# Will this change to a Trainium2 kernel pass its check?

The kernel runs 3 model parts in a row (starcoder3, gmlpb, pe) on the 8 cores of one Trainium2 chip. It is written with Tile and Bass and kept as a source tree under src/, which a build step joins into one file. The check builds it, runs it in the instruction-level simulator with the race detector on, and compares the outputs with a reference. The source before the change passes.

## The change

~~~diff
--- a/src/gmlpb/features.py
+++ b/src/gmlpb/features.py
@@ -1,14 +1,15 @@
 from src.common.kern import ACT, OP
 from src.common.norm_rows import inverse_root
-from src.common.order import Ring, section
+from src.common.order import section
 from src.common.rows import by_tile, natural
 from src.gmlpb.config import BLOCKS, KT, OWN, P, TILES
 def gates(k, b):
     m = k.mem
     with section(k, f"gm_gates{b}"):
         for t in range(TILES):
+            k.pe.matmul(k.bank(t)[:, 0:OWN], m["ones"][0:1, :], m[f"gm_bg{b}"][:], start=True, stop=False)
+        for t in range(TILES):
             psum = k.bank(t)[:, 0:OWN]
-            k.pe.matmul(psum, m["ones"][0:1, :], m[f"gm_bg{b}"][:], start=True, stop=False)
             for kt in range(KT):
                 h = m[f"gm_h{b}"][:, kt, 2 * t : 2 * t + 2, :].rearrange("q c r -> q (c r)")
                 last = k.pe.matmul(psum, h, m[f"gm_wg{b}"][:, kt, :], start=False, stop=kt == KT - 1)
@@ -64,21 +65,15 @@
     k.over(k.DVE.mark(k.dve.scalar_tensor_tensor(z, psum, gain, c, OP.mult, OP.add)), 4 + i)
     k.DVE.wait_own()
     k.over(k.DVE.mark(k.dve.tensor_tensor(z, z, m[f"gm_u{i}"][:], OP.mult)), f"gm_z{i}")
-def parts(k, b, t, banks):
-    m, bank = k.mem, banks.take(k.PE)
-    psum = k.bank(bank)
-    for i in range(2):
-        last = k.pe.matmul(psum, m[f"gm_z{i}"][:, P * t : P * t + P], m[f"gm_wout{b}{i}"][:], start=i == 0, stop=i == 1)
-    line, copy = ((k.ACT, k.act.copy), (k.DVE, k.dve.tensor_copy))[t % 2]
-    line.wait(k.PE.mark(last))
-    point = line.mark(copy(m[f"gm_part{t}"][:], psum))
-    banks.free(point)
-    k.over(point, f"gm_part{t}")
-    return point
 def output(k, b):
+    m = k.mem
     with section(k, f"gm_output{b}"):
-        banks = Ring(range(4))
-        for t in range(TILES):
-            parts(k, b, t, banks)
-        banks.over(k)
+        for i in range(2):
+            for t in range(TILES):
+                z, w = m[f"gm_z{i}"][:, P * t : P * t + P], m[f"gm_wout{b}{i}"][:]
+                last = k.PE.mark(k.pe.matmul(k.bank(t), z, w, start=i == 0, stop=i == 1))
+                if i:
+                    line, copy = ((k.ACT, k.act.copy), (k.DVE, k.dve.tensor_copy))[t % 2]
+                    line.wait(last)
+                    k.over(line.mark(copy(m[f"gm_part{t}"][:], k.bank(t))), t, f"gm_part{t}")
 
~~~

## Review

The diff moves the bias matmuls of gates ahead of the accumulations and replaces the Ring in output with fixed banks indexed by t. The first question is what src/gmlpb/features.py looks like before the change, and which banks its sections use.

~~~text
$ cat -n src/gmlpb/features.py | sed -n '1,80p'
1	from src.common.kern import ACT, OP
2	from src.common.norm_rows import inverse_root
3	from src.common.order import Ring, section
4	from src.common.rows import by_tile, natural
5	from src.gmlpb.config import BLOCKS, KT, OWN, P, TILES
6	def gates(k, b):
7	    m = k.mem
8	    with section(k, f"gm_gates{b}"):
9	        for t in range(TILES):
10	            psum = k.bank(t)[:, 0:OWN]
11	            k.pe.matmul(psum, m["ones"][0:1, :], m[f"gm_bg{b}"][:], start=True, stop=False)
12	            for kt in range(KT):
13	                h = m[f"gm_h{b}"][:, kt, 2 * t : 2 * t + 2, :].rearrange("q c r -> q (c r)")
14	                last = k.pe.matmul(psum, h, m[f"gm_wg{b}"][:, kt, :], start=False, stop=kt == KT - 1)
15	            k.ACT.wait(k.PE.mark(last))
16	            ready = k.ACT.mark(k.act.activation(m["gm_v"][:, t, :], psum, ACT.Gelu_apprx_tanh))
17	            k.over(ready, t)
18	            k.DVE.wait(ready)
19	            done = k.DVE.mark(k.dve.bn_stats(m["gm_stats"][:, t, :], m["gm_v"][:, t, :]))
20	        k.over(done, "gm_stats")
21	def values(k, b):
22	    m = k.mem
23	    with section(k, f"gm_values{b}"):
24	        for i, (first, size) in enumerate(BLOCKS):
25	            psum = k.bank(4 + i)[0:size, :]
26	            for kt in range(KT):
27	                w, h = m[f"gm_wv{b}"][:, kt, first : first + size], natural(m[f"gm_h{b}"][:, kt, :, :], 0, TILES)
28	                last = k.pe.matmul(by_tile(psum), w, h, start=kt == 0, stop=kt == KT - 1)
29	            k.ACT.wait(k.PE.mark(last))
30	            out, bias = m[f"gm_u{i}"][:], k.vec(f"gm_bv{b}", i)[0:size]
31	            k.over(k.ACT.mark(k.act.activation(out, psum, ACT.Gelu_apprx_tanh, bias=bias, scale=1.0)), 4 + i, f"gm_u{i}")
32	def normalize(k, b):
33	    m, roots = k.mem, []
34	    with section(k, f"gm_normalize{b}"):
35	        mv = m["small"][:, 0 : 2 * TILES].rearrange("p (t s) -> p t s", s=2)
36	        for half in range(2):
37	            tiles = range(2 * half, 2 * half + 2)
38	            for t in tiles:
39	                done = k.DVE.mark(k.dve.bn_aggr(mv[:, t, :], m[f"gm_allstats{b}"][:, :, t, :]))
40	            k.DVE.wait(done)
41	            roots.append(inverse_root(k, mv[:, tiles.start : tiles.stop, 1]))
42	        for half in range(2):
43	            k.DVE.wait(roots[half])
44	            for i in range(2):
45	                t = 2 * half + i
46	                args = mv[:, t, 0:1], mv[:, t, 1:2], OP.subtract, OP.mult
47	                done = k.DVE.mark(k.dve.tensor_scalar(m[f"gm_n{half}"][:, i, :], m["gm_v"][:, t, :], *args))
48	            k.over(done, f"gm_n{half}")
49	def mix(k, b):
50	    m = k.mem
51	    with section(k, f"gm_mix{b}"):
52	        for half in range(2):
53	            for i, (first, size) in enumerate(BLOCKS):
54	                psum = k.bank(4 + i)[0:size, :]
55	                for j in range(2):
56	                    n, w = m[f"gm_n{half}"][:, j, first : first + size], m[f"gm_wposT{b}"][:, 2 * half + j, :]
57	                    last = k.pe.matmul(psum, n, w, start=half + j == 0, stop=half + j == 2)
58	                if half:
59	                    gate(k, b, i, size, psum, k.PE.mark(last))
60	def gate(k, b, i, size, psum, ready):
61	    m = k.mem
62	    k.DVE.wait(ready)
63	    z, c, gain = m[f"gm_z{i}"][:], m[f"gm_c{b}{i}"][:], k.vec(f"gm_gs{b}", i)[0:size]
64	    k.over(k.DVE.mark(k.dve.scalar_tensor_tensor(z, psum, gain, c, OP.mult, OP.add)), 4 + i)
65	    k.DVE.wait_own()
66	    k.over(k.DVE.mark(k.dve.tensor_tensor(z, z, m[f"gm_u{i}"][:], OP.mult)), f"gm_z{i}")
67	def parts(k, b, t, banks):
68	    m, bank = k.mem, banks.take(k.PE)
69	    psum = k.bank(bank)
70	    for i in range(2):
71	        last = k.pe.matmul(psum, m[f"gm_z{i}"][:, P * t : P * t + P], m[f"gm_wout{b}{i}"][:], start=i == 0, stop=i == 1)
72	    line, copy = ((k.ACT, k.act.copy), (k.DVE, k.dve.tensor_copy))[t % 2]
73	    line.wait(k.PE.mark(last))
74	    point = line.mark(copy(m[f"gm_part{t}"][:], psum))
75	    banks.free(point)
76	    k.over(point, f"gm_part{t}")
77	    return point
78	def output(k, b):
79	    with section(k, f"gm_output{b}"):
80	        banks = Ring(range(4))
~~~

The file shows gates on banks 0 to TILES-1, values and mix on 4+i, and output taking banks from a Ring of four. This look asks what Ring, section and over do.

~~~text
$ cat -n src/common/order.py | sed -n '1,80p'
1	from contextlib import contextmanager
2	class Line:
3	    def __init__(self, k, engine, name):
4	        self.k, self.engine, self.count = k, engine, 0
5	        self.sem = k.tc.alloc_semaphore(name)
6	    def mark(self, instruction):
7	        instruction.then_inc(self.sem, 1)
8	        self.count += 1
9	        return self, self.count, self.k.section_id
10	    def wait(self, *points):
11	        for point in points:
12	            if isinstance(point, list):
13	                self.wait(*point)
14	            elif point and point[2] == self.k.section_id:
15	                self.engine.wait_ge(point[0].sem, point[1])
16	    def wait_own(self):
17	        self.engine.wait_ge(self.sem, self.count)
18	class Ring:
19	    def __init__(self, buffers):
20	        self.buffers, self.credit, self.turn, self.at = list(buffers), [None] * len(buffers), 0, 0
21	    def take(self, writer):
22	        self.at = self.turn % len(self.buffers)
23	        self.turn += 1
24	        writer.wait(self.credit[self.at])
25	        return self.buffers[self.at]
26	    def free(self, points, at=None):
27	        self.credit[self.at if at is None else at] = points
28	    def over(self, k):
29	        for name, points in zip(self.buffers, self.credit):
30	            if points:
31	                k.over(points, name)
32	@contextmanager
33	def section(k, name):
34	    k.section_id += 1
35	    for line in k.lines:
36	        line.count = 0
37	    k.touched, k.listed, done = {}, {}, {}
38	    with k.tc.tile_critical(name=name, done=done):
39	        yield
40	        for name, tensor in k.touched.items():
41	            points = k.listed.get(name) or [(line, line.count) for line in k.lines if line.count]
42	            for point in points:
43	                done.setdefault((point[0].sem, point[1]), []).append(tensor[:])
44	        for line in k.lines:
45	            if line.count:
46	                done.setdefault((line.sem, line.count), [])
47	    k.touched = k.listed = None
~~~

A section resets the count of each Line to 0 and hands bank and tensor release points through done; wait skips points of other sections. Hazards: interleaved accumulation across banks, PE marks doubled in each output section, and release points for banks. The value of TILES and OWN is open. Where does src name these and the tensors of gates and output?

~~~text
$ grep -rnE 'gm_part|gm_z|gm_wout|gm_bg|gm_wg|gm_h|features|gm_v\b|\"ones\"|TILES =|OWN =|KT =|BLOCKS =|^P =|^P, ' src
src/starcoder3/config.py:1:P = 128
src/starcoder3/config.py:5:KT = WIDTH // P
src/starcoder3/config.py:6:TILES, WINDOW_TILES = 5, 4
src/starcoder3/config.py:7:UP_BLOCKS = HIDDEN // CORES // P
src/starcoder3/kv.py:9:        k.pe.matmul(psum, m["ones"][0:1, 0:ROWS], m["sc_bias_kv"][:], start=True, stop=False)
src/pe/owned.py:38:    assert KT == 8
src/pe/config.py:1:P = 128
src/pe/config.py:3:KT, TILES = WIDTH // P, TOKENS // P
src/pe/config.py:7:UP_BLOCKS = HIDDEN // CORES // P
src/schedule.py:18:GAPS = {"upA": 0, "low": 3, "gm_norm": 1, "gm_h": 3, "gm_stats": 2, "gm_parts": 2}
src/common/setup.py:5:NAMES = (("ident", 128), ("ones", 128), ("causal", 128), ("window", 128), ("half_turn", 128), ("pair_turn", 128), ("wide", 256), ("pick", 256))
src/common/setup.py:22:        k.pool.memset(m["ones"][:], 1.0)
src/common/rows.py:2:P, OWN = 128, 16
src/gmlpb/config.py:1:P = 128
src/gmlpb/config.py:3:ROWS, TILES = 64, 4
src/gmlpb/config.py:4:KT = WIDTH // P
src/gmlpb/config.py:5:OWN = HALF // CORES
src/gmlpb/config.py:6:BLOCKS = ((0, 128), (128, 64))
src/gmlpb/layer.py:5:from src.gmlpb import features, loads, positions, rows
src/gmlpb/layer.py:19:    return [m[f"gm_h{b}"][:], m[f"gm_allstats{b}"][:]] + [m[f"gm_recv{b}{t}"][:] for t in range(TILES)]
src/gmlpb/layer.py:25:    meet.gather(m[f"gm_h{b}"][:], m["gm_h_own"][:], "R q b t -> S q b R t")
src/gmlpb/layer.py:27:    k.rest.fill("gm_h")
src/gmlpb/layer.py:30:    features.gates(k, b)
src/gmlpb/layer.py:34:    features.values(k, b)
src/gmlpb/layer.py:38:    features.normalize(k, b)
src/gmlpb/layer.py:39:    features.mix(k, b)
src/gmlpb/layer.py:40:    features.output(k, b)
src/gmlpb/layer.py:42:        meet.scatter_rows(m[f"gm_recv{b}{t}"][:], m[f"gm_part{t}"][:])
src/gmlpb/layer.py:43:    k.rest.fill("gm_parts")
src/gmlpb/rows.py:18:        k.over(turn_rows(k, m["gm_h_own"], n, range(KT), ready, gain, bias, turns), "gm_h_own")
src/gmlpb/plan.py:9:        at(f"gm_wg{b}", [128, KT, OWN], BF16, slot, ("sc_upA", last))
src/gmlpb/plan.py:11:        at(f"gm_wout{b}0", [128, 512], BF16, slot + 3072, ("sc_upA", last))
src/gmlpb/plan.py:12:        at(f"gm_wout{b}1", [64, 512], BF16, slot + 4096, ("sc_upA", last))
src/gmlpb/plan.py:19:        at(f"gm_bg{b}", [1, OWN], BF16, end + 1024 + 384 * b, ("start", "gm_1"))
src/gmlpb/plan.py:25:    at("gm_h0", [128, KT, 8, ROWS], BF16, low, ("gm_0", "gm_1"))
src/gmlpb/plan.py:26:    at("gm_h1", [128, KT, 8, ROWS], BF16, RD + 25600, ("gm_0", "gm_1"))
src/gmlpb/plan.py:27:    at("gm_v", [128, TILES, OWN], BF16, low + 4096, ("gm_0", "gm_1"))
src/gmlpb/plan.py:32:    at("gm_z0", [128, 512], BF16, low + 9216, ("gm_0", "gm_1"))
src/gmlpb/plan.py:33:    at("gm_z1", [64, 512], BF16, low + 10240, ("gm_0", "gm_1"))
src/gmlpb/plan.py:39:    at("gm_h_own", [128, KT, ROWS], BF16, high + 3072, ("gm_0", "gm_1"))
(57 lines in all)
~~~

TILES is 4 for gmlpb. The grep showed that src/gmlpb/layer.py calls gates, values, normalize, mix and output, with k.rest.fill before gates and after output. This look asks what runs between these sections and how gm_part is handed to the collective.

~~~text
$ cat -n src/gmlpb/layer.py | sed -n '1,60p'
1	from src.common.exchange import meeting
2	from src.common.order import section
3	from src.common.root import Output
4	from src.common.setup import turn_vectors
5	from src.gmlpb import features, loads, positions, rows
6	from src.gmlpb.config import ROWS, TILES
7	from src.pe import enter
8	from src.pe import layer as pe_layer
9	from src.pe.config import SCALE
10	def vectors(k):
11	    with section(k, "gm_vectors"):
12	        turn_vectors(k, 1, 5, scaled=[("pe_b_q", SCALE)])
13	def weights(k):
14	    for b in range(2):
15	        k.stream.send(loads.w_in(k, b) + loads.w_out(k, b) + [loads.positions(k, b)])
16	    k.stream.send(loads.late_biases(k))
17	def buffers(k, b):
18	    m = k.mem
19	    return [m[f"gm_h{b}"][:], m[f"gm_allstats{b}"][:]] + [m[f"gm_recv{b}{t}"][:] for t in range(TILES)]
20	def block(k, b, x, meet, late):
21	    m = k.mem
22	    rows.stats(k, b, x)
23	    k.rest.fill("gm_norm")
24	    rows.turn(k, b, x)
25	    meet.gather(m[f"gm_h{b}"][:], m["gm_h_own"][:], "R q b t -> S q b R t")
26	    rows.add_bias(k, b, x)
27	    k.rest.fill("gm_h")
28	    if b == 0:
29	        positions.constants(k, 1)
30	    features.gates(k, b)
31	    stats, all_ = m["gm_stats"][:].rearrange("p t s -> p (t s)"), m[f"gm_allstats{b}"][:]
32	    meet.gather(all_.rearrange("p c t s -> p c (t s)"), stats, "R p f -> S p R f")
33	    late()
34	    features.values(k, b)
35	    if b:
36	        enter.tables(k)
37	    k.rest.fill("gm_stats")
38	    features.normalize(k, b)
39	    features.mix(k, b)
40	    features.output(k, b)
41	    for t in range(TILES):
42	        meet.scatter_rows(m[f"gm_recv{b}{t}"][:], m[f"gm_part{t}"][:])
43	    k.rest.fill("gm_parts")
44	def run(k):
45	    m = k.mem
46	    low = Output(k, "y0_low", lambda t: m["sc_y0"][16 * t : 16 * t + 16, :], 512, k.outs[0][:, 0:512], range(5))
47	    outs = buffers(k, 0) + buffers(k, 1) + k.rest.buffers(range(3)) + [low.all[:]]
48	    with meeting(k, outs) as meet:
49	        block(k, 0, lambda: m["sc_y0"][0:ROWS, :], meet, lambda: low.send(meet))
50	        pe_layer.early_loads(k)
51	        rows.collect(k, 0, "gm_x")
52	        block(k, 1, lambda: m["gm_x"][:], meet, lambda: k.rest.send(meet, range(3)))
53	    return low
~~~

The grep showed a GAPS table at line 18 of src/schedule.py with gm_h, gm_stats and gm_parts. This look asks what the table gives and how the program runs.

~~~text
$ cat -n src/schedule.py | sed -n '1,80p'
1	from src.common import setup
2	from src.common.stream import Stream
3	from src.common.vectors import Vectors
4	from src.gmlpb import layer as gm_layer
5	from src.gmlpb import plan as gm_plan
6	from src.pe import layer as pe_layer
7	from src.pe import plan as pe_plan
8	from src.starcoder3 import layer, plan
9	from src.starcoder3.rest import Rest
10	def run(k):
11	    places = plan.place(k, setup.place(k, plan.S))
12	    gm_plan.place(k, places)
13	    pe_plan.place(k, places)
14	    k.vec = Vectors(k)
15	    k.stream, k.side_stream = Stream(k, "sp", k.sp, 12), Stream(k, "act", k.act, 5)
16	    with k.tc.manual_schedule():
17	        program(k)
18	GAPS = {"upA": 0, "low": 3, "gm_norm": 1, "gm_h": 3, "gm_stats": 2, "gm_parts": 2}
19	GAPS |= {"pe_norm": 1, "pe_h": 5, "pe_qkv": 2, "pe_parts": 1, "pe_h2": 4}
20	def program(k):
21	    k.rest = Rest(k, GAPS)
22	    setup.matrices(k)
23	    layer.first_loads(k)
24	    layer.queries(k)
25	    layer.attention(k)
26	    layer.mlp(k)
27	    low = gm_layer.run(k)
28	    pe_layer.run(k, [low])
~~~

The program runs in a manual schedule, and a section hands its release points through done. Which docs pages describe tile_critical and done?

~~~text
$ grep -rnE 'tile_critical|done=' docs
(library or docs, not printed)
~~~

Which lines in src use banks or Ring, so that other users of banks 0 to 3 are known?

~~~text
$ grep -rnE 'bank\(|bank16\(|next_bank|k\.ring|Ring\(|banks\b.*=|\.turn\b' src
src/starcoder3/layer.py:58:        parts = Parts(k, Ring([6, 7]), ("act",))
src/starcoder3/layer.py:83:        sums = Ring([6, 7])
src/starcoder3/layer.py:90:        parts = Parts(k, Ring([4, 5, 6]))
src/starcoder3/kv.py:8:        psum = k.bank(PSUM)[0:ROWS, :]
src/starcoder3/q.py:7:    out, first = by_tile(k.bank(bank)[:, 0 : c.size]), sum(GROUPS[:g])
src/starcoder3/q.py:21:        raws, banks = Ring([f"sc_raw{i}" for i in range(3)]), Ring([6, 7])
src/starcoder3/q.py:30:                ready, psum = group(k, pair, 3), k.bank(bank)[:, 0 : c.size]
src/starcoder3/rest.py:9:        self.k, self.gaps, self.made, self.sent, self.summed, self.turn = k, gaps, 0, 0, 0, 0
src/starcoder3/rest.py:17:        self.turn += 1
src/starcoder3/rest.py:18:        with section(k, f"sc_rest{self.turn}"):
src/starcoder3/rest.py:19:            parts = Parts(k, Ring([6, 7]), ("act",))
src/starcoder3/rest.py:36:            banks = Ring([6, 7])
src/starcoder3/rest.py:44:        return [lambda banks, i=i: down.high_rows(self.k, (A, B)[i // PIECES], 1 + i % PIECES, banks) for i in steps]
src/starcoder3/up.py:6:    m, psum = k.mem, k.bank(b)[:, 0 : chunk.size]
src/starcoder3/attend.py:17:        out=lambda: k.bank(bank)[:, P * head : P * head + P],
src/starcoder3/attend.py:28:        weights, turned = Ring([f"sc_p{i}" for i in range(3)]), Ring([f"sc_pT{i}" for i in range(3)])
src/starcoder3/attend.py:29:        self.att = Attention(k, Ring([0, 1]), weights, turned, Ring([2, 3]), k.mem["small"])
src/starcoder3/attend.py:30:        self.banks = Ring([5, 6, 7])
src/starcoder3/attend.py:42:        psum = self.k.bank(OUT)[:, 0 : P * HEADS].rearrange("q (h t) -> q h t", h=HEADS)
src/starcoder3/ln1.py:13:        n, banks, first = m["sc_n"], Ring(range(4)), 0
src/starcoder3/ln1.py:18:            point = turn_rows(k, own, view, range(first, first + blocks), scaled, gain, bias, banks, on_act=g in (1, 3))
src/starcoder3/ln1.py:35:            view = k.bank16(4 + i)[:, 0:TOKENS].rearrange("d (j p) -> d j p", p=P)
src/starcoder3/residual.py:33:        points.append(turn_rows(k, piece, view, blocks, ready, gain, bias, banks, i == 1))
src/starcoder3/residual.py:36:    name, banks = chunk.name, Ring(free)
src/pe/layer.py:44:            sums, turns = Ring([0, 1]), Ring([2, 3])
src/pe/layer.py:55:            banks, parts = Ring([0, 1, 2, 3]), Parts(k, Ring([4, 5, 6, 7]))
src/pe/layer.py:65:                k.over(owned.collect_piece(k, 1, j, m[f"pe_y{j}"][:], Ring([j])), f"pe_y{j}")
src/pe/mlp.py:8:        psum = k.bank(bank)[:, 0:TOKENS]
src/pe/enter.py:15:        n, banks = m["pe_n"][:].rearrange("r (k p) -> r k p", p=P), Ring([0, 1])
src/pe/enter.py:19:            points.append(turn_rows(k, own, n, range(4), ready, *shifted, banks, on_act=half == 1))
src/pe/attend.py:16:        out=lambda: k.bank(bank)[dims, 0:P],
src/pe/attend.py:22:    weights, turned = Ring([f"pe_p{i}" for i in range(3)]), Ring([f"pe_pT{i}" for i in range(3)])
src/pe/attend.py:23:    att, banks = Attention(k, Ring([0, 1]), weights, turned, Ring([2, 3]), m["small"]), Ring([5, 6, 7])
src/pe/attend.py:34:        return m["pe_mix"][:, P * t : P * t + P], k.bank(OUT)[:, 0:P]
src/pe/qkv.py:9:    out = k.bank(which)[:, 0:TOKENS]
src/pe/qkv.py:17:        raws, banks = Ring([f"pe_raw{i}" for i in range(3)]), Ring([3, 4])
src/common/flip.py:4:    view = k.bank16(bank)[:, 0 : n * width].rearrange("p (n w) -> p n w", w=width)
src/common/flip.py:16:def turn_rows(k, own, n, blocks, ready, gain, bias, banks, on_act=False):
src/common/parts.py:2:    def __init__(self, k, banks, engines=("act", "dve")):
src/common/parts.py:3:        self.k, self.banks, self.turn, self.last = k, banks, 0, {}
(83 lines in all)
~~~

Docs point to lines 118 to 160 of programming-models/02-tile.md for sections with done; the src list of bank users was cut at 40 of 83 lines, so it is not complete. Rest in src/starcoder3/rest.py opens sections with Ring([6, 7]). What does an engine wait for at entry of a done section, and what does a key cover?

~~~text
$ cat -n docs/trainium-docs/programming-models/02-tile.md | sed -n '116,170p'
(library or docs, not printed)
~~~

The gates marks are unchanged and output now marks eight matmuls. This look asks for the rule on start and stop flags and on the accumulation groups of PSUM banks in the docs.

~~~text
$ grep -rnE 'start=|accumulation group|start flag|stop=|zero region' docs
(library or docs, not printed)
~~~

Each bias and accumulation group has its own bank, and the docs keep what a start clears inside the one bank of its output, so the interleaving is legal there; Rest uses banks 6 and 7. Hazard left: banks 1 to 3 are now written before gm_h is awaited. Which sections in src/starcoder3/layer.py used banks 0 to 3?

~~~text
$ cat -n src/starcoder3/layer.py | sed -n '35,114p'
35	    k.stream.send([loads.w_o(k, h) for h in range(3)] + [loads.w_up(k, g) for g in range(4)])
36	    other_vectors(k)
37	    for c in (A, B):
38	        residual.add_bias(k, c, "b_o")
39	    q.run(k)
40	def attention(k):
41	    m, woven = k.mem, attend.Woven(k)
42	    outs = [m[f"sc_recv{t}"][:] for t in range(TILES)] + [m[f"sc_h2{c.name}{half}"][:] for c in (A, B) for half in range(2)]
43	    with meeting(k, outs) as meet:
44	        woven.run("sc_att0", 11)
45	        attend.send(k, meet, [0, 1])
46	        def sum_piece(mixed, j):
47	            residual.collect_piece(k, A, j, woven.banks)
48	        woven.run("sc_att1", 2)
49	        woven.extra = [lambda mixed, j=j: sum_piece(mixed, j) for j in range(COLS)]
50	        woven.parts.evacuate_by(("act",))
51	        woven.run("sc_att2", 1)
52	        attend.send(k, meet, [2])
53	        k.stream.hold(["sc_recv2"])
54	        k.stream.send([loads.w_down(k, b) for b in range(3)])
55	        woven.run("sc_att3", 2)
56	        residual.norm(k, A)
57	        woven.run("sc_att4", 1)
58	        parts = Parts(k, Ring([6, 7]), ("act",))
59	        def last_pieces(half):
60	            attend.project(k, parts, TILES - 1, half)
61	            parts.banks.over(k)
62	        residual.turn_and_send(k, A, meet, [1, 2, 3], last_pieces)
63	        with section(k, "sc_att5"):
64	            for j in range(2, COLS):
65	                attend.project(k, parts, TILES - 1, j)
66	            parts.banks.over(k)
67	        attend.send(k, meet, range(3, TILES))
68	        residual.add_bias(k, A, "b_down")
69	        gm_layer.vectors(k)
70	        up.blocks(k, A, 0)
71	        sum_b(k)
72	        up.blocks(k, A, 1, range(3))
73	        residual.turn_and_send(k, B, meet, [0, 1, 6, 7])
74	        up.blocks(k, A, 1, range(3, UP_BLOCKS))
75	        residual.add_bias(k, B, "b_down")
76	    k.stream.hold(["sc_recv4"])
77	    k.stream.send([loads.w_down(k, b) for b in range(3, UP_BLOCKS)])
78	    gm_layer.weights(k)
79	    for b in range(2):
80	        gm_positions.permute(k, b)
81	def sum_b(k):
82	    with section(k, "sc_sumB"):
83	        sums = Ring([6, 7])
84	        for j in range(COLS):
85	            residual.collect_piece(k, B, j, sums)
86	        sums.over(k)
87	    residual.norm(k, B)
88	def low_columns(k, tiles, meet):
89	    with section(k, f"sc_low{tiles[0]}"):
90	        parts = Parts(k, Ring([4, 5, 6]))
91	        for t in tiles:
92	            down.group(k, parts, t, 0)
93	        parts.banks.over(k)
94	    down.send(k, meet, "low", tiles)
95	def mlp(k):
96	    m = k.mem
97	    with meeting(k, [m[f"sc_low_recv{t}"][:] for t in range(TILES)]) as meet:
98	        low_columns(k, A.tiles, meet)
99	        for b in range(2):
100	            gm_positions.transpose(k, b)
101	        k.rest.fill("upA")
102	        gm_positions.constants(k, 0)
103	        for half in range(2):
104	            up.blocks(k, B, half)
105	        low_columns(k, B.tiles, meet)
106	        k.rest.fill("low")
107	    with section(k, "sc_low"):
108	        k.over(down.low_rows(k, 3), 3, "sc_y0")
~~~

The grep of bank users showed src/starcoder3/up.py line 6 with k.bank(b). This look asks which banks the up products hold and at which point they are released.

~~~text
$ cat -n src/starcoder3/up.py | sed -n '1,40p'
1	from src.common.kern import ACT
2	from src.common.order import section
3	from src.common.rows import by_tile, natural
4	from src.starcoder3.config import HALF, KT, P, UP_BLOCKS
5	def half_block(k, chunk, half, b):
6	    m, psum = k.mem, k.bank(b)[:, 0 : chunk.size]
7	    for i in range(HALF):
8	        kt, h = HALF * half + i, m[f"sc_h2{chunk.name}{half}"]
9	        w = m[f"sc_wup{kt // 6}"][:, kt % 6, P * b : P * b + P]
10	        product = k.pe.matmul(by_tile(psum), w, natural(h[:, :, i, :], 0, chunk.n), start=kt == 0, stop=kt == KT - 1)
11	    product = k.PE.mark(product)
12	    if half:
13	        k.ACT.wait(product)
14	        hid = m[f"sc_hid{chunk.name}"][:, b, :]
15	        done = k.ACT.mark(k.act.activation(hid, psum, ACT.Gelu_apprx_tanh, bias=k.vec("sc_b_up", b), scale=1.0))
16	        k.over(done, b)
17	    return product
18	def blocks(k, chunk, half, which=range(UP_BLOCKS)):
19	    with section(k, f"sc_up{chunk.name}{half}{which.start}"):
20	        for b in which:
21	            half_block(k, chunk, half, b)
~~~

The section sc_low at line 108 lists bank 3 at the point that down.low_rows returns; up lists its last reader. Does low_rows return a point that covers the last read of bank 3?

~~~text
$ cat -n src/starcoder3/down.py | sed -n '1,60p'
1	from src.common.collect import add_parts, shifted
2	from src.common.kern import OP
3	from src.starcoder3.config import A, B, CHUNKS, COLS, P, ROWS, UP_BLOCKS
4	def group(k, parts, t, j, ready=None):
5	    m, chunk = k.mem, A if t < B.first else B
6	    hid, at = m[f"sc_hid{chunk.name}"], P * (t - chunk.first)
7	    pairs = [(hid[:, b, at : at + P], m[f"sc_wdown{b}"][:, 512 * j : 512 * j + 512]) for b in range(UP_BLOCKS)]
8	    if j == 0:
9	        parts.group(f"sc_low_part{t}", m[f"sc_low_part{t}"][:], pairs, ready)
10	    else:
11	        out = m[f"sc_high_part{t}"][:, 512 * (j - 1) : 512 * j]
12	        parts.group(f"sc_high_part{t}", out, pairs, ready)
13	def send(k, meet, which, tiles):
14	    for t in tiles:
15	        meet.scatter_rows(k.mem[f"sc_{which}_recv{t}"][:], k.mem[f"sc_{which}_part{t}"][:])
16	def low_rows(k, bank):
17	    m, cols = k.mem, slice(0, 512)
18	    received = [m[f"sc_low_recv{t}"][:] for t in range(5)]
19	    residual = [(shifted(k, c.rows, 16 * c.first, ROWS), m[f"sc_x1{c.name}"][:, cols]) for c in CHUNKS]
20	    psum, summed = add_parts(k, bank, received, ROWS, residual)
21	    k.DVE.wait(summed)
22	    return k.DVE.mark(k.dve.tensor_copy(m["sc_y0"][:], psum))
23	def high_rows(k, chunk, j, banks):
24	    m, rows, cols, bank = k.mem, chunk.rows, slice(512 * j, 512 * j + 512), banks.take(k.PE)
25	    x1 = m[f"sc_x1{chunk.name}"]
26	    received = [m[f"sc_high_recv{t}"][:, 512 * (j - 1) : 512 * j] for t in chunk.tiles]
27	    psum, summed = add_parts(k, bank, received, rows, [])
28	    k.DVE.wait(summed)
29	    point = k.DVE.mark(k.dve.tensor_tensor(x1[:, cols], psum, x1[:, cols], OP.add))
30	    banks.free(point)
31	    return point
32	assert COLS == 6
~~~

low_rows returns the mark of its copy out of bank 3, and line 108 lists that, so bank 3 is closed. Will the check accept the interleaved groups?

## Verdict

1. The change issues all four bias matmuls of gates first, and output runs gm_z0 for every tile before gm_z1, with fixed banks t and a PE mark on each matmul.
2. Accumulation groups: four groups are open at once, each in bank t of its own; the docs keep what a start clears inside the one bank of its output, so no start clears another group. Both chains keep start and stop.
3. Ring guarded reuse of a bank inside output. TILES is 4, so four turns on four banks never reused one.
4. Counts: the copy of tile t waits for the mark of its own gm_z1 matmul, PE count 5+t. Lines reset per section, and Tile raises the body's waits on a listed semaphore by what it counted before the section, so increments of earlier sections do not reach it.
5. Release: bank t and gm_part{t} are listed at that copy's point; operands without a listing use the final counts.
6. Weightiest: banks 1 to 3 are written before gm_h or gm_z1 is awaited. Where later code depends on a section's use of a listed tensor, Tile has it wait for the listed point; up lists its activation, low_rows its copy (bank 3), gates its activation, output its copies. Rest uses banks 6 and 7. These are earlier work in a manual order, so no cycle is visible.

Forecast: passes.

## The check

~~~text
tile_stack_starcoder3_gmlpb_pe.py: 50 modules, 1789 lines
Relative error of output 0 in the simulator: 5.283e-03
Relative error of output 1 in the simulator: 7.853e-03
Relative error of output 2 in the simulator: 8.303e-03
1 passed
~~~

## What the pass rests on

The check passed, with relative errors of 5.283e-03, 7.853e-03 and 8.303e-03, so the interleaved groups are accepted. The safety of the new order in output rests most on one bank per tile. Does the simulator stop, and with which message, when tiles t and t+2 share a bank while both groups are open?

In output of src/gmlpb/features.py the gm_z0 matmuls of all four tiles come before any gm_z1 matmul, so four accumulation groups are open together. A bank of its own for each tile keeps the start of one group from touching another. With bank t % 2, tile 2 starts in bank 0 while the group of tile 0 is still open, as its stop comes with gm_z1. The docs on PSUM say that the simulator's group check raises on such a start in the same bank and partition quadrants, unless the matmul opts out of the check.

~~~diff
--- a/src/gmlpb/features.py
+++ b/src/gmlpb/features.py
@@ -71,9 +71,9 @@
         for i in range(2):
             for t in range(TILES):
                 z, w = m[f"gm_z{i}"][:, P * t : P * t + P], m[f"gm_wout{b}{i}"][:]
-                last = k.PE.mark(k.pe.matmul(k.bank(t), z, w, start=i == 0, stop=i == 1))
+                last = k.PE.mark(k.pe.matmul(k.bank(t % 2), z, w, start=i == 0, stop=i == 1))
                 if i:
                     line, copy = ((k.ACT, k.act.copy), (k.DVE, k.dve.tensor_copy))[t % 2]
                     line.wait(last)
-                    k.over(line.mark(copy(m[f"gm_part{t}"][:], k.bank(t))), t, f"gm_part{t}")
+                    k.over(line.mark(copy(m[f"gm_part{t}"][:], k.bank(t % 2))), t % 2, f"gm_part{t}")
 
~~~

The build should succeed and the simulator should stop at the gm_z0 matmul of tile 2 in gm_output0, with the PSUM group check complaining of a start in bank 0 while a group is open there.

~~~text
tile_stack_starcoder3_gmlpb_pe.py: 50 modules, 1789 lines
E   concourse.bass_interp.WorkerFailure: Worker process crashed during simulation: 2 (exit code 1), 4 (exit code 1), 8 (exit code 1)
E   Worker 2 raised RuntimeError: I-5309: start=True matmul into bank0 clears the has_written bits of its PSUM bank on partitions 0-127 while an accumulation group is still open there (no stop=True yet): that group's next start=False matmul would overwrite its partial sums instead of accumulating
E   caused by RuntimeError: in instruction I-5309: OpDebugInfo(OpDebugInfoData { op_name: None, tensorizer_id: None, filename: Some("tile_stack_starcoder3_gmlpb_pe.py"), lineno: Some(617), bass_funcname: Some("gmlpb_features__output"), kernel_name: Some("test_tile_stack_starcoder3_gmlpb_pe:timed_kernel"), 
E   (The other workers' errors are in this exception's `raised`, and on stderr.)
1 failed
~~~

## Why

In src/gmlpb/features.py, the changed output starts the gm_z0 matmuls of all four tiles before any gm_z1 matmul stops a group, and each tile t accumulates in its own bank t. That version passed. With bank t % 2 instead, the run failed: a start=True matmul of gmlpb_features__output hit bank0 while an accumulation group was still open there. The runs do not isolate the similar interleaving in gates, the PE marks that the copies wait for, or the release points handed to done. In output, the version that failed started a group in a bank where another was still open, while the two that passed did not: before the change each group stopped before the next started, and afterwards each open group had its own bank.

Read before the verdict: src/gmlpb/features.py:1-80, src/common/order.py:1-80, src/gmlpb/layer.py:1-60, src/schedule.py:1-80, docs/trainium-docs/programming-models/02-tile.md:116-170, src/starcoder3/layer.py:35-114, src/starcoder3/up.py:1-40, src/starcoder3/down.py:1-60.
